# Will this change to a Trainium2 kernel pass its check?

The kernel runs 3 model parts in a row (tinyllama, hgrn, minicpm2) on the 8 cores of one Trainium2 chip. It is written with Tile and Bass and kept as a source tree under src/, which a build step joins into one file. The check builds it, runs it in the instruction-level simulator with the race detector on, and compares the outputs with a reference. The source before the change passes.

## The change

~~~diff
--- a/src/common/boxes.py
+++ b/src/common/boxes.py
@@ -30,6 +30,9 @@
         spare, busy = self.wide[0][(self.turn[0] + 1) % 2], self.wide[1][(self.turn[1] + 1) % 2]
         flat += [spare[0:HALF, 0:n], busy[0:HALF, n // 2 : n + n // 2]]
         return [x.rearrange("p (r f) -> p r f", r=CORES) for x in flat]
+    def spare(self, c):
+        n = CORES * 2 * WIDTH
+        return self.hid[:, c * n : (c + 1) * n].rearrange("p (r j t) -> p r j t", r=CORES, j=2)
     def hidden(self, first, tiles):
         lo, n = first * CORES * WIDTH, tiles * CORES * WIDTH
         return self.hid[:, lo : lo + n].rearrange("p (r i t) -> p r i t", r=CORES, i=tiles)
--- a/src/common/glu.py
+++ b/src/common/glu.py
@@ -15,31 +15,32 @@
             self.banks = [self.kit.bank("acc", [P, 2, t]) for _ in self.tiles]
             self.factors.sums()
         lo, hi = len(self.feed) * n // parts, len(self.feed) * (n + 1) // parts
-        for ps, (first, m) in zip(self.banks, self.tiles):
-            for at, (k, rows, x) in enumerate(self.feed[lo:hi], lo):
+        for ps, first in zip(self.banks, self.tiles):
+            for at, (k, x) in enumerate(self.feed[lo:hi], lo):
                 for half, w in enumerate(self.weights):
-                    nc.tensor.matmul(ps[0:m, half, :], w.at(k, first, m, rows), x, start=at == half == 0, stop=at == len(self.feed) - 1, skip_group_check=True)
+                    done = nc.tensor.matmul(ps[:, half, :], w.at(k, first, P), x, start=at == half == 0, stop=at == len(self.feed) - 1, skip_group_check=True)
         if n == 0:
             self.factors.spread()
+        return done
     def settle(self):
         for i, ps in enumerate(self.banks):
             self.leave(i, ps)
     def tile(self, i):
-        nc, (lo, m), t = self.kit.nc, self.tiles[i], self.hid.shape[-1]
+        nc, lo, t = self.kit.nc, self.tiles[i], self.hid.shape[-1]
         if i == 0:
             self.factors.sums()
         ps = self.kit.bank("acc", [P, 2, t])
         for half, w in enumerate(self.weights):
-            accumulate(nc, ps[0:m, half, :], [(w.at(k, lo, m, rows), x) for k, rows, x in self.feed])
+            accumulate(nc, ps[:, half, :], [(w.at(k, lo, P), x) for k, x in self.feed])
         if i == 0:
             self.factors.spread()
         self.leave(i, ps)
     def leave(self, i, ps):
-        nc, m, t = self.kit.nc, self.tiles[i][1], self.hid.shape[-1]
+        nc, t = self.kit.nc, self.hid.shape[-1]
         both, act = self.kit.glu_work(i)
-        nc.vector.tensor_mul(both[0:m], ps[0:m], self.factors.out[0:m].unsqueeze(1).to_broadcast([m, 2, t]))
-        nc.scalar.activation(act[0:m], both[0:m, 0, :], ACT.Silu)
-        nc.vector.tensor_mul(self.hid[0:m, i, :], act[0:m], both[0:m, 1, :])
+        nc.vector.tensor_mul(both[:], ps[:], self.factors.out[:].unsqueeze(1).to_broadcast([P, 2, t]))
+        nc.scalar.activation(act[:], both[:, 0, :], ACT.Silu)
+        nc.vector.tensor_mul(self.hid[:, i, :], act[:], both[:, 1, :])
         if self.box is not None and i % 2:
             self.kit.line.gather(self.box[:, :, i - 1 : i + 1, :], self.hid[:, i - 1 : i + 1, :])
 class Parts:
@@ -51,7 +52,7 @@
         ps = self.kit.bank("acc", [P, 2, self.hid.shape[-1]])
         for j in range(2):
             col = (2 * s + j) * P
-            self.last = accumulate(self.kit.nc, ps[:, j, :], [(self.w.at(i, col, P, m), self.hid[0:m, i, :]) for i, (_, m) in enumerate(self.tiles)])
+            self.last = accumulate(self.kit.nc, ps[:, j, :], [(self.w.at(i, col, P), self.hid[:, i, :]) for i in range(len(self.tiles))])
         self.evac.copy(self.part[:, s], ps[:])
 def close(kit, got, x1, out):
     nc = kit.nc
@@ -73,11 +74,10 @@
             self.ps = self.kit.bank("acc", [P, 2, t])
         for r in range(self.box.shape[1]):
             for i in range(first, min(first + 2, last)):
-                m = self.tiles[i][1]
                 for j in range(2):
                     begin, end = first == r == i == j == 0, r == self.box.shape[1] - 1 and i == last - 1
-                    lhsT = self.w.at(r * last + i, j * P, P, m)
-                    done = nc.tensor.matmul(self.ps[:, j, :], lhsT, self.box[0:m, r, i, :], start=begin, stop=end, skip_group_check=True)
+                    lhsT = self.w.at(r * last + i, j * P, P)
+                    done = nc.tensor.matmul(self.ps[:, j, :], lhsT, self.box[:, r, i, :], start=begin, stop=end, skip_group_check=True)
                     self.arrived.setdefault(first // 2, done)
     def leave(self):
         self.kit.nc.vector.tensor_add(self.out, self.ps[:], self.x1)
--- a/src/common/weights.py
+++ b/src/common/weights.py
@@ -12,9 +12,9 @@
         self.ranges = part_sizes(k, parts)
         self.tiles = tiles or [kit.take(f"{name}.{i}") for i in range(parts)]
         self.place = {kk: (i, kk - a) for i, (a, b) in enumerate(self.ranges) for kk in range(a, b)}
-    def at(self, k, lo, n, p=P):
+    def at(self, k, lo, n):
         i, kk = self.place[k]
-        return self.tiles[i][0:p, kk, lo : lo + n]
+        return self.tiles[i][:, kk, lo : lo + n]
     def loads(self, *sources):
         out = []
         for tile, (a, b) in zip(self.tiles, self.ranges):
--- a/src/hgrn/config.py
+++ b/src/hgrn/config.py
@@ -6,7 +6,7 @@
 CH = 192
 CT = 96
 HID = 512
-HID_TILES = tuple((i * 128, 128) for i in range(4))
+HID_TILES = (0, 128, 256, 384)
 SHIFT = 1.5
 SHARDS = {
     "hgrn_w_y": (None, ALL),
--- a/src/hgrn/ffn.py
+++ b/src/hgrn/ffn.py
@@ -14,7 +14,7 @@
     gx_all, ss_all = kit.kept["h_feed"][c]
     rstd, hid = kit.take(f"h_rstd{c}"), kit.take(f"h_hid{c}")
     factors = norms.Factors(kit, ss_all[0:OWNERS, :], kit.take(f"h_rstd_col{c}"), rstd, D)
-    feed = [(k, P, gx_all[:, k // 2, k % 2, :]) for k in range(KT)]
+    feed = [(k, gx_all[:, k // 2, k % 2, :]) for k in range(KT)]
     return glu.GateUp(kit, feed, kit.kept["h_w_gu"], HID_TILES, factors, hid, box(kit, c))
 def box(kit, c):
     return kit.boxes.hidden(c * len(HID_TILES), len(HID_TILES))
--- a/src/schedule.py
+++ b/src/schedule.py
@@ -80,22 +80,25 @@
     push(h_project.loads(kit) + h_oproj.loads(kit), after=down.last)
 def second_layer(kit):
     push = kit.stream.push
-    up = t_ffn.gate_up(kit, 1).steps()
-    steps.run(up[:3])
+    up = t_ffn.gate_up(kit, 1)
+    wave = up.wave_steps(4)
+    steps.run(wave[:1])
     mark = t_ffn.close(kit, 0)
     h_enter.send(kit, 0)
-    steps.run(up[3:4])
+    push(h_ffn.loads(kit), after=mark)
+    steps.run(wave[1:2])
     h_enter.send_sums(kit, 0)
-    push(h_ffn.loads(kit), after=mark)
-    steps.run(up[4:])
+    steps.run(wave[2:])
+    push(m_cache.key_loads(kit) + m_qkv.loads(kit) + h_ffn.down_loads(kit))
+    ahead = h_project.steps(kit, 0)
+    steps.run(ahead[:4])
     down = t_ffn.down(kit, 1)
     steps.run(down.steps())
     t_ffn.deal(kit, 1)
-    push(m_cache.key_loads(kit) + m_qkv.loads(kit) + h_ffn.down_loads(kit))
-    steps.run(h_project.steps(kit, 0))
+    steps.run(ahead[4:])
+    h_oproj.send(kit, 0)
     t_ffn.close(kit, 1)
     h_enter.send(kit, 1)
-    h_oproj.send(kit, 0)
     h_oproj.run(kit, 0)
     h_enter.send_sums(kit, 1)
     m_cache.turn_keys(kit, Evac(kit.nc), range(0, 3))
@@ -117,14 +120,12 @@
     push = kit.stream.push
     push(m_oproj.loads(kit) + m_ffn.loads(kit), after=m_qkv.run(kit))
     m_attention.scores(kit)
-    for c in range(COUNT):
-        for i in range(2):
-            done.store(c, i, toks[0][c], kit.outs[0])
+    for layer, out in enumerate(kit.outs[:2]):
+        for c in range(COUNT):
+            for i in range(2):
+                done.store(c, i, toks[layer][c], out)
     m_attention.mix(kit)
     m_oproj.run(kit)
-    for c in range(COUNT):
-        for i in range(2):
-            done.store(c, i, toks[1][c], kit.outs[1])
     m_ffn.run(kit)
     m_close.run(kit)
 
--- a/src/tinyllama/config.py
+++ b/src/tinyllama/config.py
@@ -5,7 +5,8 @@
 E = 64
 HID = 704
 OWN = 256
-HID_TILES = ((0, 128), (128, 128), (256, 128), (384, 128), (512, 128), (640, 64))
+HID_TILES = (0, 128, 256, 384, 512, HID - 128)
+REPEATED = 64
 TILES = 3
 SCALE = 0.125
 GU_PARTS = 4
--- a/src/tinyllama/ffn.py
+++ b/src/tinyllama/ffn.py
@@ -3,27 +3,29 @@
 from src.common.stream import Load
 from src.common.types import CORES, P
 from src.common.weights import Weights, rows, zipped
-from src.tinyllama.config import D, GU_PARTS, HID_TILES, KT
+from src.tinyllama.config import D, GU_PARTS, HID, HID_TILES, KT, REPEATED
 def loads(kit):
     kit.kept["t_w_gu"] = pair = [Weights(kit, f"t_w_{name}", KT, GU_PARTS) for name in ("gate", "up")]
     return zipped(*[w.loads((0, rows(kit.ins[f"tinyllama_w_{name}"]))) for w, name in zip(pair, ("gate", "up"))])
 def down_loads(kit):
     kit.kept["t_w_down"] = w = Weights(kit, "t_w_down", len(HID_TILES), len(HID_TILES))
-    src = kit.ins["tinyllama_w_down"]
-    return [Load(tile, ((tile[0:m, 0, :], src[lo : lo + m, :]),)) for tile, (lo, m) in zip(w.tiles, HID_TILES)]
+    src, last = kit.ins["tinyllama_w_down"], w.tiles[-1]
+    kit.nc.gpsimd.memset(last[0:REPEATED], 0.0)
+    loads = [Load(tile, ((tile[:, 0, :], src[lo : lo + P, :]),)) for tile, lo in zip(w.tiles, HID_TILES[:-1])]
+    return loads + [Load(last, ((last[REPEATED:P, 0, :], src[HID - P + REPEATED : HID, :]),))]
 def gate_up(kit, c):
     gx_all, ss_all = kit.kept["t_feed"][c]
     rstd, hid = kit.take(f"t_rstd{c}"), kit.take(f"t_hid{c}")
     factors = norms.Factors(kit, ss_all, kit.take(f"t_rstd_col{c}"), rstd, D)
-    feed = [(2 * r + j, P, gx_all[:, r, j, :]) for r in range(CORES) for j in range(2)]
+    feed = [(2 * r + j, gx_all[:, r, j, :]) for r in range(CORES) for j in range(2)]
     kit.kept.setdefault("t_hid", []).append(hid)
     return glu.GateUp(kit, feed, kit.kept["t_w_gu"], HID_TILES, factors, hid)
 def down(kit, c):
-    part = kit.kept["t_part"] = kit.take(f"t_part{c}")
+    part = kit.kept["t_part"] = kit.boxes.spare(c)
     return glu.Parts(kit, kit.kept["t_hid"][c], kit.kept["t_w_down"], HID_TILES, part, Evac(kit.nc))
 def deal(kit, c):
     got = kit.boxes.next(c)
-    kit.line.scatter(got, kit.kept.pop("t_part")[:])
+    kit.line.scatter(got, kit.kept.pop("t_part"))
     kit.kept.setdefault("t_got", []).append(got)
 def close(kit, c):
     y = kit.take(f"t_y{c}")
--- a/src/tinyllama/plan.py
+++ b/src/tinyllama/plan.py
@@ -1,7 +1,7 @@
 from src.common import weights
 from src.common.arena import Buf, each
 from src.common.chunks import HALF, HALVES, TOKENS, WIDTH
-from src.common.types import BF16, CORES, F32, P
+from src.common.types import BF16, F32, P
 from src.tinyllama.config import D, E, GU_PARTS, HEADS, HID, HID_TILES, KT, OWN, TILES
 PLAN = [
     *[Buf(f"t_x{j}", (P, D), BF16, "start", "start") for j in range(TILES)],
@@ -37,7 +37,6 @@
     *weights.bufs("t_w_gate", KT, HID, GU_PARTS, "start", "t_ffn1"),
     *weights.bufs("t_w_up", KT, HID, GU_PARTS, "start", "t_ffn1"),
     *weights.bufs("t_w_down", len(HID_TILES), D, len(HID_TILES), "start", "h_project"),
-    *each("t_part", (P, CORES, 2, WIDTH), BF16, "t_ffn", "h_project"),
     *each("t_hid", (P, len(HID_TILES), WIDTH), BF16, "t_ffn", "h_project"),
     *each("t_y", (P, 2, WIDTH), BF16, "t_ffn", "m_close"),
 ]
~~~

## Review

The diff adds a spare method to src/common/boxes.py that hands out slices of self.hid. This read asks how hid, wide and the turns are allocated there and which other methods hand out the same columns.

~~~text
$ cat -n src/common/boxes.py | sed -n '1,60p'
1	from src.common.arena import Buf
2	from src.common.chunks import COUNT, HALF, WIDTH
3	from src.common.types import BF16, CORES, F32, P
4	HID_TILES = 8
5	PLAN = [
6	    *[Buf(f"box{c}{i}", (P, CORES * 2 * WIDTH), BF16, "start", "end") for c in range(COUNT) for i in range(2)],
7	    *[Buf(f"row_box{c}{i}", (CORES, WIDTH), F32, "start", "end") for c in range(COUNT) for i in range(2)],
8	    Buf("hid_box", (P, CORES * HID_TILES * WIDTH), BF16, "start", "end"),
9	]
10	class Boxes:
11	    def __init__(self, arena):
12	        self.wide = [[arena.take(f"box{c}{i}") for i in range(2)] for c in range(COUNT)]
13	        self.rows = [[arena.take(f"row_box{c}{i}") for i in range(2)] for c in range(COUNT)]
14	        self.hid = arena.take("hid_box")
15	        self.turn, self.row_turn = [0] * COUNT, [0] * COUNT
16	    def all(self):
17	        pairs = [box for kind in (self.wide, self.rows) for pair in kind for box in pair]
18	        return [box[:] for box in (*pairs, self.hid)]
19	    def next(self, c, width=WIDTH, parts=2):
20	        box = self.wide[c][self.turn[c] % 2]
21	        self.turn[c] += 1
22	        return box[:, 0 : CORES * parts * width].rearrange("p (r j t) -> p r j t", r=CORES, j=parts)
23	    def next_row(self, c):
24	        box = self.rows[c][self.row_turn[c] % 2]
25	        self.row_turn[c] += 1
26	        return box[:]
27	    def outputs(self):
28	        n = CORES * 2 * P
29	        flat = [self.hid[0:HALF, i * n : (i + 1) * n] for i in range(CORES * HID_TILES * WIDTH // n)]
30	        spare, busy = self.wide[0][(self.turn[0] + 1) % 2], self.wide[1][(self.turn[1] + 1) % 2]
31	        flat += [spare[0:HALF, 0:n], busy[0:HALF, n // 2 : n + n // 2]]
32	        return [x.rearrange("p (r f) -> p r f", r=CORES) for x in flat]
33	    def hidden(self, first, tiles):
34	        lo, n = first * CORES * WIDTH, tiles * CORES * WIDTH
35	        return self.hid[:, lo : lo + n].rearrange("p (r i t) -> p r i t", r=CORES, i=tiles)
~~~

The diff reorders second_layer in src/schedule.py and moves weight loads earlier. This read asks what order of stages stands before second_layer in the source that passes.

~~~text
$ cat -n src/schedule.py | sed -n '1,80p'
1	from src.common import boxes, consts, outputs, steps, workspace
2	from src.common.arena import Arena
3	from src.common.banks import Banks
4	from src.common.chunks import COUNT
5	from src.common.evac import Evac
6	from src.common.exchange import Line
7	from src.common.kit import Kit
8	from src.common.outputs import Outputs
9	from src.common.stream import Stream
10	from src.common.types import PE, POOL
11	from src.hgrn import enter as h_enter
12	from src.hgrn import ffn as h_ffn
13	from src.hgrn import oproj as h_oproj
14	from src.hgrn import plan as h_plan
15	from src.hgrn import project as h_project
16	from src.hgrn import vectors as h_vectors
17	from src.minicpm2 import attention as m_attention
18	from src.minicpm2 import cache as m_cache
19	from src.minicpm2 import close as m_close
20	from src.minicpm2 import ffn as m_ffn
21	from src.minicpm2 import oproj as m_oproj
22	from src.minicpm2 import plan as m_plan
23	from src.minicpm2 import qkv as m_qkv
24	from src.minicpm2 import setup as m_setup
25	from src.tinyllama import attention as t_attention
26	from src.tinyllama import embed as t_embed
27	from src.tinyllama import ffn as t_ffn
28	from src.tinyllama import oproj as t_oproj
29	from src.tinyllama import plan as t_plan
30	from src.tinyllama import qkv as t_qkv
31	from src.tinyllama import vectors as t_vectors
32	def run(tc, ins, outs):
33	    plan = [*consts.PLAN, *workspace.PLAN, *boxes.PLAN, *outputs.PLAN, *t_plan.PLAN, *h_plan.PLAN, *m_plan.PLAN]
34	    with tc.sbuf_pool(name="arena", bufs=1) as sbuf, tc.psum_pool(name="banks", bufs=1) as psum:
35	        arena = Arena(sbuf, plan)
36	        mail = boxes.Boxes(arena)
37	        kit = Kit(tc, tc.nc, ins, outs, arena, Banks(psum), Stream(tc), mail, Line(tc, mail.all()))
38	        with tc.manual_schedule(engines={PE, POOL}):
39	            first_loads(kit)
40	            first_layer(kit)
41	            second_layer(kit)
42	            third_layer(kit)
43	def first_loads(kit):
44	    push = kit.stream.push
45	    push(t_embed.loads(kit))
46	    kit.start()
47	    t_embed.small_loads(kit)
48	    push(t_qkv.loads(kit))
49	    kit.find_core()
50	    push(t_oproj.loads(kit))
51	def first_layer(kit):
52	    push = kit.stream.push
53	    t_embed.run(kit)
54	    t_qkv.double_key(kit)
55	    t_qkv.run(kit)
56	    late = t_ffn.loads(kit)
57	    push(late[:6])
58	    t_vectors.add(kit)
59	    h_vectors.add(kit)
60	    m_setup.vectors(kit)
61	    t_attention.start(kit)
62	    t_attention.scores(kit, 0)
63	    t_attention.scores(kit, 1)
64	    t_attention.mix(kit, 0)
65	    t_attention.scores(kit, 2)
66	    t_attention.mix(kit, 1)
67	    t_oproj.send(kit, 0)
68	    t_attention.mix(kit, 2)
69	    t_oproj.send(kit, 1)
70	    kit.vectors.finish()
71	    h_project.biases(kit)
72	    m_setup.matrices(kit)
73	    for c in range(COUNT):
74	        mark = t_oproj.run(kit, c)
75	    push(late[6:] + t_ffn.down_loads(kit), after=mark)
76	    steps.run(t_ffn.gate_up(kit, 0).wave_steps(4))
77	    down = t_ffn.down(kit, 0)
78	    steps.run(down.steps())
79	    t_ffn.deal(kit, 0)
80	    push(h_project.loads(kit) + h_oproj.loads(kit), after=down.last)
~~~

Boxes.all hands hid_box and the wide boxes to Line. This read asks how Line orders scatter and gather against earlier local accesses of a box, since t_part now lies in hid_box.

~~~text
$ cat -n src/common/exchange.py | sed -n '1,20p'
1	from src.common.types import CORES
2	CHIP = [list(range(CORES))]
3	MOVES = 48
4	SPREAD = "R p j t -> S p R j t"
5	DEAL = "R p S j t -> S p R j t"
6	ROWS = "R p t -> S (R p) t"
7	class Line:
8	    def __init__(self, tc, boxes):
9	        self.tc = tc
10	        with tc.collective(replica_groups=CHIP, shared_outs=boxes, sems=MOVES, stream="line") as self.cc:
11	            self.cc.wait_entry_barrier(synchronizes=boxes)
12	            self.free = list(self.cc.sems)
13	    def gather(self, dst, src, pattern=SPREAD):
14	        self._move(dst, src, repeat=pattern)
15	    def scatter(self, dst, src, pattern=DEAL):
16	        self._move(dst, src, rearrange=pattern)
17	    def _move(self, dst, src, **form):
18	        sem = self.free.pop(0)
19	        inc = self.cc.remote_dma_broadcast_einops(dst, src, remote_sem=sem, **form)
20	        self.cc.wait_inc(sem, inc, acquire=[dst])
~~~

The diff printed only the start of second_layer and one hunk of third_layer. This read asks for the full order of those two functions before the change.

~~~text
$ cat -n src/schedule.py | sed -n '76,129p'
76	    steps.run(t_ffn.gate_up(kit, 0).wave_steps(4))
77	    down = t_ffn.down(kit, 0)
78	    steps.run(down.steps())
79	    t_ffn.deal(kit, 0)
80	    push(h_project.loads(kit) + h_oproj.loads(kit), after=down.last)
81	def second_layer(kit):
82	    push = kit.stream.push
83	    up = t_ffn.gate_up(kit, 1).steps()
84	    steps.run(up[:3])
85	    mark = t_ffn.close(kit, 0)
86	    h_enter.send(kit, 0)
87	    steps.run(up[3:4])
88	    h_enter.send_sums(kit, 0)
89	    push(h_ffn.loads(kit), after=mark)
90	    steps.run(up[4:])
91	    down = t_ffn.down(kit, 1)
92	    steps.run(down.steps())
93	    t_ffn.deal(kit, 1)
94	    push(m_cache.key_loads(kit) + m_qkv.loads(kit) + h_ffn.down_loads(kit))
95	    steps.run(h_project.steps(kit, 0))
96	    t_ffn.close(kit, 1)
97	    h_enter.send(kit, 1)
98	    h_oproj.send(kit, 0)
99	    h_oproj.run(kit, 0)
100	    h_enter.send_sums(kit, 1)
101	    m_cache.turn_keys(kit, Evac(kit.nc), range(0, 3))
102	    steps.run(h_project.steps(kit, 1))
103	    h_oproj.send(kit, 1)
104	    push(m_cache.value_loads(kit), after=kit.kept["h_arrived"])
105	    steps.run(h_ffn.gate_up(kit, 0).steps())
106	    h_oproj.run(kit, 1)
107	    m_setup.blanks(kit)
108	    m_qkv.double(kit)
109	    m_cache.turn_keys(kit, Evac(kit.nc), range(3, 12))
110	    steps.run(h_ffn.down(kit, 0).steps())
111	    steps.run(h_ffn.gate_up(kit, 1).steps())
112	    steps.run(h_ffn.down(kit, 1).steps())
113	def third_layer(kit):
114	    m_qkv.enter(kit)
115	    done = Outputs(kit)
116	    toks = [[done.turn(layer, c, kit.kept[name][c]) for c in range(COUNT)] for layer, name in enumerate(("t_y", "h_y"))]
117	    push = kit.stream.push
118	    push(m_oproj.loads(kit) + m_ffn.loads(kit), after=m_qkv.run(kit))
119	    m_attention.scores(kit)
120	    for c in range(COUNT):
121	        for i in range(2):
122	            done.store(c, i, toks[0][c], kit.outs[0])
123	    m_attention.mix(kit)
124	    m_oproj.run(kit)
125	    for c in range(COUNT):
126	        for i in range(2):
127	            done.store(c, i, toks[1][c], kit.outs[1])
128	    m_ffn.run(kit)
129	    m_close.run(kit)
~~~

The diff makes second_layer use wave_steps and the banks list of GateUp. This read asks for lines 1 to 80 of src/common/glu.py, with the bank life in wave and steps.

~~~text
$ cat -n src/common/glu.py | sed -n '1,80p'
1	from src.common import norms
2	from src.common.matmul import accumulate
3	from src.common.types import ACT, P
4	class GateUp:
5	    def __init__(self, kit, feed, weights, tiles, factors, hid, box=None):
6	        self.kit, self.feed, self.weights, self.tiles, self.factors, self.hid = kit, feed, weights, tiles, factors, hid
7	        self.box = box
8	    def steps(self):
9	        return [lambda i=i: self.tile(i) for i in range(len(self.tiles))]
10	    def wave_steps(self, parts):
11	        return [*[lambda n=n: self.wave(n, parts) for n in range(parts)], self.settle]
12	    def wave(self, n, parts):
13	        nc, t = self.kit.nc, self.hid.shape[-1]
14	        if n == 0:
15	            self.banks = [self.kit.bank("acc", [P, 2, t]) for _ in self.tiles]
16	            self.factors.sums()
17	        lo, hi = len(self.feed) * n // parts, len(self.feed) * (n + 1) // parts
18	        for ps, (first, m) in zip(self.banks, self.tiles):
19	            for at, (k, rows, x) in enumerate(self.feed[lo:hi], lo):
20	                for half, w in enumerate(self.weights):
21	                    nc.tensor.matmul(ps[0:m, half, :], w.at(k, first, m, rows), x, start=at == half == 0, stop=at == len(self.feed) - 1, skip_group_check=True)
22	        if n == 0:
23	            self.factors.spread()
24	    def settle(self):
25	        for i, ps in enumerate(self.banks):
26	            self.leave(i, ps)
27	    def tile(self, i):
28	        nc, (lo, m), t = self.kit.nc, self.tiles[i], self.hid.shape[-1]
29	        if i == 0:
30	            self.factors.sums()
31	        ps = self.kit.bank("acc", [P, 2, t])
32	        for half, w in enumerate(self.weights):
33	            accumulate(nc, ps[0:m, half, :], [(w.at(k, lo, m, rows), x) for k, rows, x in self.feed])
34	        if i == 0:
35	            self.factors.spread()
36	        self.leave(i, ps)
37	    def leave(self, i, ps):
38	        nc, m, t = self.kit.nc, self.tiles[i][1], self.hid.shape[-1]
39	        both, act = self.kit.glu_work(i)
40	        nc.vector.tensor_mul(both[0:m], ps[0:m], self.factors.out[0:m].unsqueeze(1).to_broadcast([m, 2, t]))
41	        nc.scalar.activation(act[0:m], both[0:m, 0, :], ACT.Silu)
42	        nc.vector.tensor_mul(self.hid[0:m, i, :], act[0:m], both[0:m, 1, :])
43	        if self.box is not None and i % 2:
44	            self.kit.line.gather(self.box[:, :, i - 1 : i + 1, :], self.hid[:, i - 1 : i + 1, :])
45	class Parts:
46	    def __init__(self, kit, hid, w_down, tiles, part, evac):
47	        self.kit, self.hid, self.w, self.tiles, self.part, self.evac = kit, hid, w_down, tiles, part, evac
48	    def steps(self):
49	        return [lambda s=s: self.owner(s) for s in range(self.part.shape[1])]
50	    def owner(self, s):
51	        ps = self.kit.bank("acc", [P, 2, self.hid.shape[-1]])
52	        for j in range(2):
53	            col = (2 * s + j) * P
54	            self.last = accumulate(self.kit.nc, ps[:, j, :], [(self.w.at(i, col, P, m), self.hid[0:m, i, :]) for i, (_, m) in enumerate(self.tiles)])
55	        self.evac.copy(self.part[:, s], ps[:])
56	def close(kit, got, x1, out):
57	    nc = kit.nc
58	    ps = kit.bank("acc", list(x1.shape))
59	    for r in range(got.shape[1]):
60	        done = nc.tensor.matmul(ps[:].rearrange("p j t -> p (j t)"), kit.consts.ident[:], got[:, r].rearrange("p j t -> p (j t)"), start=r == 0, stop=r == got.shape[1] - 1)
61	    nc.vector.tensor_add(out, ps[:], x1)
62	    return done
63	class Down:
64	    def __init__(self, kit, box, w_down, tiles, x1, out):
65	        self.kit, self.box, self.w, self.tiles, self.x1, self.out = kit, box, w_down, tiles, x1, out
66	        self.arrived = {}
67	    def steps(self):
68	        pairs = range(0, len(self.tiles), 2)
69	        return [*[lambda i=i: self.pair(i) for i in pairs], self.leave]
70	    def pair(self, first):
71	        nc, t, last = self.kit.nc, self.out.shape[-1], len(self.tiles)
72	        if first == 0:
73	            self.ps = self.kit.bank("acc", [P, 2, t])
74	        for r in range(self.box.shape[1]):
75	            for i in range(first, min(first + 2, last)):
76	                m = self.tiles[i][1]
77	                for j in range(2):
78	                    begin, end = first == r == i == j == 0, r == self.box.shape[1] - 1 and i == last - 1
79	                    lhsT = self.w.at(r * last + i, j * P, P, m)
80	                    done = nc.tensor.matmul(self.ps[:, j, :], lhsT, self.box[0:m, r, i, :], start=begin, stop=end, skip_group_check=True)
~~~

glu.py showed GateUp.wave taking one acc bank per hidden tile and close taking another acc bank. This read asks how many acc banks exist and how a taken bank is released.

~~~text
$ cat -n src/common/banks.py | sed -n '1,11p'
1	from concourse import mybir
2	BANK_BYTES = 2048
3	RINGS = {"acc": (0, 1, 2, 3, 4, 5), "wide": (0, 2, 4), "tr": (6, 7)}
4	class Banks:
5	    def __init__(self, pool):
6	        self.pool, self.turn, self.count = pool, dict.fromkeys(RINGS, 0), 0
7	    def take(self, ring, shape, dtype=mybir.dt.float32):
8	        bank = RINGS[ring][self.turn[ring] % len(RINGS[ring])]
9	        self.turn[ring] += 1
10	        self.count += 1
11	        return self.pool.tile(list(shape), dtype, name=f"{ring}{self.count}", offset=bank * BANK_BYTES)
~~~

RINGS gives acc six banks, 0 to 5, and the wave of six tiles takes all six before t_ffn.close takes a seventh turn. This docs search asks how a tile placed at an offset over a live tile is ordered or released.

~~~text
$ grep -rnE 'offset=|overlap|releas|deadlock' docs
(library or docs, not printed)
~~~

The glu.close lines take an acc bank and matmul into it. This read asks whether t_ffn.close in src/tinyllama/ffn.py goes through that function and what else the old file does with t_part and t_w_down.

~~~text
$ cat -n src/tinyllama/ffn.py | sed -n '1,31p'
1	from src.common import glu, norms
2	from src.common.evac import Evac
3	from src.common.stream import Load
4	from src.common.types import CORES, P
5	from src.common.weights import Weights, rows, zipped
6	from src.tinyllama.config import D, GU_PARTS, HID_TILES, KT
7	def loads(kit):
8	    kit.kept["t_w_gu"] = pair = [Weights(kit, f"t_w_{name}", KT, GU_PARTS) for name in ("gate", "up")]
9	    return zipped(*[w.loads((0, rows(kit.ins[f"tinyllama_w_{name}"]))) for w, name in zip(pair, ("gate", "up"))])
10	def down_loads(kit):
11	    kit.kept["t_w_down"] = w = Weights(kit, "t_w_down", len(HID_TILES), len(HID_TILES))
12	    src = kit.ins["tinyllama_w_down"]
13	    return [Load(tile, ((tile[0:m, 0, :], src[lo : lo + m, :]),)) for tile, (lo, m) in zip(w.tiles, HID_TILES)]
14	def gate_up(kit, c):
15	    gx_all, ss_all = kit.kept["t_feed"][c]
16	    rstd, hid = kit.take(f"t_rstd{c}"), kit.take(f"t_hid{c}")
17	    factors = norms.Factors(kit, ss_all, kit.take(f"t_rstd_col{c}"), rstd, D)
18	    feed = [(2 * r + j, P, gx_all[:, r, j, :]) for r in range(CORES) for j in range(2)]
19	    kit.kept.setdefault("t_hid", []).append(hid)
20	    return glu.GateUp(kit, feed, kit.kept["t_w_gu"], HID_TILES, factors, hid)
21	def down(kit, c):
22	    part = kit.kept["t_part"] = kit.take(f"t_part{c}")
23	    return glu.Parts(kit, kit.kept["t_hid"][c], kit.kept["t_w_down"], HID_TILES, part, Evac(kit.nc))
24	def deal(kit, c):
25	    got = kit.boxes.next(c)
26	    kit.line.scatter(got, kit.kept.pop("t_part")[:])
27	    kit.kept.setdefault("t_got", []).append(got)
28	def close(kit, c):
29	    y = kit.take(f"t_y{c}")
30	    kit.kept.setdefault("t_y", []).append(y)
31	    return glu.close(kit, kit.kept["t_got"][c], kit.kept["t_x1"][c][:], y[:])
~~~

src/tinyllama/ffn.py line 31 shows t_ffn.close goes through glu.close and its acc bank. The docs search pointed to 02-tile.md lines 29, 48 and 50 for tile offsets. This read asks what happens to an older tile that is used after an overlapping one is taken.

~~~text
$ cat -n docs/trainium-docs/programming-models/02-tile.md | sed -n '26,85p'
(library or docs, not printed)
~~~

The page says overlapping offset tiles may exist and the first write of the newer one waits for the last use of the older one. On those words close waits for wave uses traced later. Besides the acc ring, the t_part alias to hid_box is open: hidden columns are filled by remote gathers of the HGRN feed-forward. This read asks how src/hgrn/ffn.py gathers into hidden.

~~~text
$ cat -n src/hgrn/ffn.py | sed -n '1,24p'
1	from src.common import glu, norms
2	from src.common.stream import Load
3	from src.common.types import CORES, P
4	from src.common.weights import Weights, rows, zipped
5	from src.hgrn.config import D, HID_TILES, KT, OWN, OWNERS
6	def loads(kit):
7	    kit.kept["h_w_gu"] = pair = [Weights(kit, f"h_w_{name}", KT, 1) for name in ("gate", "up")]
8	    return zipped(*[w.loads((0, rows(kit.ins[f"hgrn_w_m{name}"]))) for w, name in zip(pair, ("gate", "up"))])
9	def down_loads(kit):
10	    tile = kit.take("h_w_down.0")
11	    kit.kept["h_w_down"] = Weights(kit, "h_w_down", CORES * len(HID_TILES), 1, [tile])
12	    return [Load(tile, ((tile[:], rows(kit.ins["hgrn_w_mdown"][:, kit.own_clipped(OWN, D)])),))]
13	def gate_up(kit, c):
14	    gx_all, ss_all = kit.kept["h_feed"][c]
15	    rstd, hid = kit.take(f"h_rstd{c}"), kit.take(f"h_hid{c}")
16	    factors = norms.Factors(kit, ss_all[0:OWNERS, :], kit.take(f"h_rstd_col{c}"), rstd, D)
17	    feed = [(k, P, gx_all[:, k // 2, k % 2, :]) for k in range(KT)]
18	    return glu.GateUp(kit, feed, kit.kept["h_w_gu"], HID_TILES, factors, hid, box(kit, c))
19	def box(kit, c):
20	    return kit.boxes.hidden(c * len(HID_TILES), len(HID_TILES))
21	def down(kit, c):
22	    y = kit.take(f"h_y{c}")
23	    kit.kept.setdefault("h_y", []).append(y)
24	    return glu.Down(kit, box(kit, c), kit.kept["h_w_down"], HID_TILES, kit.kept["h_x1"][c][:], y[:])
~~~

For the acc ring it is still open whether PE must keep trace order under manual_schedule. This search asks where the docs explain manual_schedule and the deadlock message.

~~~text
$ grep -rnE 'manual_schedule|done=|Deadlock detected|program order' docs/trainium-docs/programming-models
(library or docs, not printed)
~~~

02-tile.md lines 184 and 206 answer the order question: inside a manual_schedule region that lists PE, PE issues as written, and an instruction there that needs a pool slot freed only by a later one on the same engine stops the compile with a deadlock. The question for the run is whether the closed PE cycle on the acc ring stops the build; the alias point stays open.

## Verdict

1. The change replaces up.steps() for TinyLlama chunk 1 with wave_steps(4), then puts t_ffn.close(kit, 0) between wave 0 and waves 1 to 3.
2. Before, GateUp.tile (glu.py 27-36) took one acc bank, finished its matmuls and read it in leave before the next step, so close on the same ring met no unfinished tile. In first_layer line 76 the wave ran to settle without another acc request.
3. Now wave 0 takes one acc bank for each of six HID_TILES (glu.py 15). RINGS (banks.py 3) has six, so close (ffn.py 31, glu.py 58), the seventh turn, gets the bank of the first wave tile.
4. 02-tile.md line 48: the first write to an overlapping tile waits for the last use of the tiles written earlier there. That use is settle's read, after waves 1 to 3 on PE.
5. schedule.py 38 sets PE to manual order, and 02-tile.md 184 and 206 keep written order. The first matmul of close stands before waves 1 to 3 and waits for what follows them: a cycle, which weighs most.
6. Open: t_part in hid_box columns that later HGRN gathers fill; close(1) standing before them likely orders this. The build likely reports the cycle first.

Forecast: deadlock.

## The check

~~~text
tile_stack_tinyllama_hgrn_minicpm2.py: 46 modules, 1465 lines
E   concourse.bass_interp.DeadlockException: Deadlock detected!
E   Tile h_w_down.0_1454 (needed by I-3242, InstRemoteWaitInc from src/common/stream.py:17) is waiting for a slot of tag 'offset=123392 bytes=16384 bufs=1 align_bytes=32' of pool 'arena' (bufs=1); live tiles on the bytes of that tag's free slots: t_w_gate.1_435, t_w_gate.2_436.
E   Tile m_w_gate.0_2563 (needed by I-3257, InstRemoteWaitInc from src/common/stream.py:17) is waiting for a slot of tag 'offset=68608 bytes=11520 bufs=1 align_bytes=32' of pool 'arena' (bufs=1); live tiles on the bytes of that tag's free slots: h_w_o_1163, h_w_up.0_1259.
E   Tile m_w_o_2562 (needed by I-3252, InstRemoteWaitInc from src/common/stream.py:17) is waiting for a slot of tag 'offset=111936 bytes=9216 bufs=1 align_bytes=32' of pool 'arena' (bufs=1); live tiles on the bytes of that tag's free slots: h_w_yuf.0_1162.
E   Tile m_w_once_1453 (needed by I-3237, InstRemoteWaitInc from src/common/stream.py:17) is waiting for a slot of tag 'offset=100416 bytes=7680 bufs=1 align_bytes=32' of pool 'arena' (bufs=1); live tiles on the bytes of that tag's free slots: t_w_down.3_772, t_w_down.4_773, t_w_down.5_774.
E   Tile acc77_1241 (needed by I-1242, InstMatmult from src/common/glu.py:61) is waiting for a slot of tag 'offset=0 bytes=2048 bufs=1 align_bytes=32' of pool 'banks' (bufs=1); all of that tag's slots are held by acc69_1177.
E   Tile m_k_sb.0_1449 (needed by I-3217, InstRemoteWaitInc from src/common/stream.py:17) is waiting for a slot of tag 'offset=168960 bytes=3840 bufs=1 align_bytes=32' of pool 'arena' (bufs=1); live tiles on the bytes of that tag's free slots: t_rstd1_1174.
E   If the tiles on a line above must be live at the same time, raise bufs= for their tag or give some of them another tag.
E   If tiles on the same bytes must be live at the same time, give one of them other bytes, for example with offset= or a larger ring window.
Core 0 deadlocked waiting for tile slot h_w_down.0_1454 (space=SB, bytes=2097152, tag=Some("offset=123392 bytes=16384 bufs=1 align_bytes=32_arena_95")) in I-3242
Core 0 deadlocked waiting for tile slot m_w_gate.0_2563 (space=SB, bytes=1474560, tag=Some("offset=68608 bytes=11520 bufs=1 align_bytes=32_arena_95")) in I-3257
Core 0 deadlocked waiting for tile slot m_w_o_2562 (space=SB, bytes=1179648, tag=Some("offset=111936 bytes=9216 bufs=1 align_bytes=32_arena_95")) in I-3252
Core 0 deadlocked waiting for tile slot m_w_once_1453 (space=SB, bytes=983040, tag=Some("offset=100416 bytes=7680 bufs=1 align_bytes=32_arena_95")) in I-3237
Core 0 deadlocked waiting for tile slot acc77_1241 (space=PSUM, bytes=262144, tag=Some("offset=0 bytes=2048 bufs=1 align_bytes=32_banks_98")) in I-1242
Core 0 deadlocked waiting for tile slot m_k_sb.0_1449 (space=SB, bytes=491520, tag=Some("offset=168960 bytes=3840 bufs=1 align_bytes=32_arena_95")) in I-3217
(cores stuck: [0]; every core's waits and its program are in check.log)
1 failed
~~~

## Finding the cause

The run answered with a deadlock at the build: acc77, needed at src/common/glu.py:61, waits for offset 0 of banks, held by acc69. This read asks which function line 61 lies in after the change, and which lines around the waves take banks.

~~~text
$ cat -n src/common/glu.py | sed -n '12,64p'
12	    def wave(self, n, parts):
13	        nc, t = self.kit.nc, self.hid.shape[-1]
14	        if n == 0:
15	            self.banks = [self.kit.bank("acc", [P, 2, t]) for _ in self.tiles]
16	            self.factors.sums()
17	        lo, hi = len(self.feed) * n // parts, len(self.feed) * (n + 1) // parts
18	        for ps, first in zip(self.banks, self.tiles):
19	            for at, (k, x) in enumerate(self.feed[lo:hi], lo):
20	                for half, w in enumerate(self.weights):
21	                    done = nc.tensor.matmul(ps[:, half, :], w.at(k, first, P), x, start=at == half == 0, stop=at == len(self.feed) - 1, skip_group_check=True)
22	        if n == 0:
23	            self.factors.spread()
24	        return done
25	    def settle(self):
26	        for i, ps in enumerate(self.banks):
27	            self.leave(i, ps)
28	    def tile(self, i):
29	        nc, lo, t = self.kit.nc, self.tiles[i], self.hid.shape[-1]
30	        if i == 0:
31	            self.factors.sums()
32	        ps = self.kit.bank("acc", [P, 2, t])
33	        for half, w in enumerate(self.weights):
34	            accumulate(nc, ps[:, half, :], [(w.at(k, lo, P), x) for k, x in self.feed])
35	        if i == 0:
36	            self.factors.spread()
37	        self.leave(i, ps)
38	    def leave(self, i, ps):
39	        nc, t = self.kit.nc, self.hid.shape[-1]
40	        both, act = self.kit.glu_work(i)
41	        nc.vector.tensor_mul(both[:], ps[:], self.factors.out[:].unsqueeze(1).to_broadcast([P, 2, t]))
42	        nc.scalar.activation(act[:], both[:, 0, :], ACT.Silu)
43	        nc.vector.tensor_mul(self.hid[:, i, :], act[:], both[:, 1, :])
44	        if self.box is not None and i % 2:
45	            self.kit.line.gather(self.box[:, :, i - 1 : i + 1, :], self.hid[:, i - 1 : i + 1, :])
46	class Parts:
47	    def __init__(self, kit, hid, w_down, tiles, part, evac):
48	        self.kit, self.hid, self.w, self.tiles, self.part, self.evac = kit, hid, w_down, tiles, part, evac
49	    def steps(self):
50	        return [lambda s=s: self.owner(s) for s in range(self.part.shape[1])]
51	    def owner(self, s):
52	        ps = self.kit.bank("acc", [P, 2, self.hid.shape[-1]])
53	        for j in range(2):
54	            col = (2 * s + j) * P
55	            self.last = accumulate(self.kit.nc, ps[:, j, :], [(self.w.at(i, col, P), self.hid[:, i, :]) for i in range(len(self.tiles))])
56	        self.evac.copy(self.part[:, s], ps[:])
57	def close(kit, got, x1, out):
58	    nc = kit.nc
59	    ps = kit.bank("acc", list(x1.shape))
60	    for r in range(got.shape[1]):
61	        done = nc.tensor.matmul(ps[:].rearrange("p j t -> p (j t)"), kit.consts.ident[:], got[:, r].rearrange("p j t -> p (j t)"), start=r == 0, stop=r == got.shape[1] - 1)
62	    nc.vector.tensor_add(out, ps[:], x1)
63	    return done
64	class Down:
~~~

banks.py line 3 gives acc banks 0 to 5, while a tr ring of banks 6 and 7 exists. This search asks for every line that takes a tr bank and every call of glu.close, so that moving close to tr can be weighed.

~~~text
$ grep -rnE 'bank\("tr"|glu\.close\(|t_ffn\.close' src
src/minicpm2/attention.py:14:    ps = kit.bank("tr", [P, POS_TILES + 1, HEADS], dtype=BF16)
src/minicpm2/cache.py:20:        ps = kit.bank("tr", [P, POS_TILES, P], dtype=BF16)
src/schedule.py:86:    mark = t_ffn.close(kit, 0)
src/schedule.py:100:    t_ffn.close(kit, 1)
src/common/outputs.py:11:        ps = self.kit.bank("tr", [HALF, HALVES, 2, P], dtype=BF16)
src/common/consts.py:49:        ps = self.kit.bank("tr", [P, P], dtype=BF16)
src/common/rope.py:11:    ps = kit.bank("tr", [P, tiles, P], dtype=BF16)
src/common/norms.py:17:    ps = kit.bank("tr", [1, row.shape[-1]])
src/common/norms.py:26:        ps = kit.bank("tr", [n, parts])
src/common/norms.py:36:    ps = kit.bank("tr", [P, parts * n])
src/tinyllama/attention.py:26:        ps = kit.bank("tr", [P, j + 1, P], dtype=BF16)
src/tinyllama/ffn.py:33:    return glu.close(kit, kit.kept["t_got"][c], kit.kept["t_x1"][c][:], y[:])
~~~

The output also lists SBUF slots such as m_w_once on t_w_down bytes as waiting. This search in check.log asks which instructions stand blocked and what they name, to tell the root wait from the ones that follow it.

~~~text
$ grep -rnE 'I-1242|acc77|acc69|glu.py|waiting|blocked' check.log
2:Core 0, ins I-1243, InstMatmult from src/common/glu.py:61 deadlocked waiting for instruction I-1242, InstMatmult from src/common/glu.py:61 to start in instruction I-1243
3:Core 0, ins I-1244, InstMatmult from src/common/glu.py:61 deadlocked waiting for instruction I-1243, InstMatmult from src/common/glu.py:61 to start in instruction I-1244
4:Core 0, ins I-1245, InstMatmult from src/common/glu.py:61 deadlocked waiting for instruction I-1244, InstMatmult from src/common/glu.py:61 to start in instruction I-1245
5:Core 0, ins I-1246, InstMatmult from src/common/glu.py:61 deadlocked waiting for instruction I-1245, InstMatmult from src/common/glu.py:61 to start in instruction I-1246
6:Core 0, ins I-1247, InstMatmult from src/common/glu.py:61 deadlocked waiting for instruction I-1246, InstMatmult from src/common/glu.py:61 to start in instruction I-1247
7:Core 0, ins I-1248, InstMatmult from src/common/glu.py:61 deadlocked waiting for instruction I-1247, InstMatmult from src/common/glu.py:61 to start in instruction I-1248
8:Core 0, ins I-1249, InstMatmult from src/common/glu.py:61 deadlocked waiting for instruction I-1248, InstMatmult from src/common/glu.py:61 to start in instruction I-1249
9:Core 0, ins I-1250, InstTensorTensor from src/common/glu.py:62 deadlocked waiting for instruction I-1249, InstMatmult from src/common/glu.py:61 to complete in instruction I-1250
10:Core 0, ins I-1253, InstTensorScalarPtr from src/hgrn/enter.py:9 deadlocked waiting for instruction I-1250, InstTensorTensor from src/common/glu.py:62 to complete in instruction I-1253
11:Core 0, ins I-1254, InstTensorScalarPtr from src/hgrn/enter.py:9 deadlocked waiting for instruction I-1250, InstTensorTensor from src/common/glu.py:62 to complete in instruction I-1254
12:Core 0, ins I-1255, InstActivation from src/hgrn/enter.py:10 deadlocked waiting for instruction I-1250, InstTensorTensor from src/common/glu.py:62 to complete in instruction I-1255
13:Core 0, ins I-1256, InstRemoteDMABroadcastHostgenTriggerAnt from src/common/exchange.py:19 deadlocked waiting for instruction I-1253, InstTensorScalarPtr from src/hgrn/enter.py:9 to complete in instruction I-1256
14:Core 0, ins I-1256, InstRemoteDMABroadcastHostgenTriggerAnt from src/common/exchange.py:19 deadlocked waiting for instruction I-1254, InstTensorScalarPtr from src/hgrn/enter.py:9 to complete in instruction I-1256
15:Core 0, ins I-1257, InstRemoteWaitInc from src/common/exchange.py:20 deadlocked waiting for instruction I-1256, InstRemoteDMABroadcastHostgenTriggerAnt from src/common/exchange.py:19 to complete in instruction I-1257
16:Core 0, ins I-1261, BassTileCriticalSection from src/common/stream.py:17 deadlocked waiting for instruction I-1249, InstMatmult from src/common/glu.py:61 to complete in instruction I-1261
17:Core 0, ins I-1263, InstRemoteWaitInc from src/common/stream.py:17 deadlocked waiting for instruction I-1261, BassTileCriticalSection from src/common/stream.py:17 to start in instruction I-1263
[cut]
~~~

The m_w_once, m_k_sb and h_w_down loads of the message were moved ahead of t_ffn.down in second_layer. This read asks for the new order there, to see whether those waits form a cycle of their own.

~~~text
$ cat -n src/schedule.py | sed -n '76,132p'
76	    steps.run(t_ffn.gate_up(kit, 0).wave_steps(4))
77	    down = t_ffn.down(kit, 0)
78	    steps.run(down.steps())
79	    t_ffn.deal(kit, 0)
80	    push(h_project.loads(kit) + h_oproj.loads(kit), after=down.last)
81	def second_layer(kit):
82	    push = kit.stream.push
83	    up = t_ffn.gate_up(kit, 1)
84	    wave = up.wave_steps(4)
85	    steps.run(wave[:1])
86	    mark = t_ffn.close(kit, 0)
87	    h_enter.send(kit, 0)
88	    push(h_ffn.loads(kit), after=mark)
89	    steps.run(wave[1:2])
90	    h_enter.send_sums(kit, 0)
91	    steps.run(wave[2:])
92	    push(m_cache.key_loads(kit) + m_qkv.loads(kit) + h_ffn.down_loads(kit))
93	    ahead = h_project.steps(kit, 0)
94	    steps.run(ahead[:4])
95	    down = t_ffn.down(kit, 1)
96	    steps.run(down.steps())
97	    t_ffn.deal(kit, 1)
98	    steps.run(ahead[4:])
99	    h_oproj.send(kit, 0)
100	    t_ffn.close(kit, 1)
101	    h_enter.send(kit, 1)
102	    h_oproj.run(kit, 0)
103	    h_enter.send_sums(kit, 1)
104	    m_cache.turn_keys(kit, Evac(kit.nc), range(0, 3))
105	    steps.run(h_project.steps(kit, 1))
106	    h_oproj.send(kit, 1)
107	    push(m_cache.value_loads(kit), after=kit.kept["h_arrived"])
108	    steps.run(h_ffn.gate_up(kit, 0).steps())
109	    h_oproj.run(kit, 1)
110	    m_setup.blanks(kit)
111	    m_qkv.double(kit)
112	    m_cache.turn_keys(kit, Evac(kit.nc), range(3, 12))
113	    steps.run(h_ffn.down(kit, 0).steps())
114	    steps.run(h_ffn.gate_up(kit, 1).steps())
115	    steps.run(h_ffn.down(kit, 1).steps())
116	def third_layer(kit):
117	    m_qkv.enter(kit)
118	    done = Outputs(kit)
119	    toks = [[done.turn(layer, c, kit.kept[name][c]) for c in range(COUNT)] for layer, name in enumerate(("t_y", "h_y"))]
120	    push = kit.stream.push
121	    push(m_oproj.loads(kit) + m_ffn.loads(kit), after=m_qkv.run(kit))
122	    m_attention.scores(kit)
123	    for layer, out in enumerate(kit.outs[:2]):
124	        for c in range(COUNT):
125	            for i in range(2):
126	                done.store(c, i, toks[layer][c], out)
127	    m_attention.mix(kit)
128	    m_oproj.run(kit)
129	    m_ffn.run(kit)
130	    m_close.run(kit)
~~~

check.log lines 2 to 28 show the root: the close matmuls wait for I-1242, and I-1268 of the next wave waits for I-1249 of close. h_project steps now also precede t_ffn.down, so this read asks for the HGRN buffer epochs that may share bytes with t_w_down or t_hid.

~~~text
$ cat -n src/hgrn/plan.py | sed -n '1,30p'
1	from src.common import weights
2	from src.common.arena import Buf, each
3	from src.common.chunks import HALF, HALVES, WIDTH
4	from src.common.types import BF16, CORES, F32, P
5	from src.hgrn.config import CH, CT, D, HID, HID_TILES, KT, OWN
6	SCRATCH = ("pre", "side", "keep", "lose", "feed")
7	PLAN = [
8	    *weights.bufs("h_w_yuf", KT, 3 * CH, 1, "t_attend", "h_mix"),
9	    Buf("h_w_o", (CT, 2 * CORES, OWN), BF16, "t_attend", "h_ffn"),
10	    *weights.bufs("h_w_gate", KT, HID, 1, "t_attend", "h_ffn"),
11	    *weights.bufs("h_w_up", KT, HID, 1, "t_attend", "h_ffn"),
12	    *weights.bufs("h_w_down", CORES * len(HID_TILES), OWN, 1, "h_project", "h_close"),
13	    Buf("h_half_bias", (CT, 2), F32, "start", "h_mix"),
14	    *each("h_gy", (P, 2, WIDTH), BF16, "t_ffn1", "h_mix"),
15	    *each("h_sq0", (P, 2, WIDTH), BF16, "t_ffn1", "h_mix"),
16	    *each("h_ss0", (1, WIDTH), F32, "t_ffn1", "h_mix"),
17	    *each("h_rstd0_col", (HALF, HALVES), F32, "h_project", "h_mix"),
18	    *each("h_rstd0", (P, WIDTH), F32, "h_project", "h_mix"),
19	    *[Buf(f"h_{name}{m}", (CT, 3 if name == "pre" else 1, WIDTH), F32, "h_project", "h_mix") for m in range(2) for name in SCRATCH],
20	    *[b for m in range(2) for b in each(f"h_trail{m}_", (CT, 1, WIDTH), F32, "h_project", "h_mix")],
21	    *each("h_mixT", (CT, 2, WIDTH), BF16, "h_project", "h_mix"),
22	    *each("h_x1", (P, 2, WIDTH), F32, "h_mix", "h_close"),
23	    *each("h_sq", (P, 2, WIDTH), BF16, "h_mix", "h_ffn"),
24	    *each("h_gx", (P, 2, WIDTH), BF16, "h_mix", "h_ffn"),
25	    *each("h_ss", (1, WIDTH), F32, "h_mix", "h_ffn"),
26	    *each("h_rstd_col", (HALF, HALVES), F32, "h_ffn", "h_ffn"),
27	    *each("h_rstd", (P, WIDTH), F32, "h_ffn", "h_ffn"),
28	    *each("h_hid", (P, len(HID_TILES), WIDTH), BF16, "h_ffn", "h_close"),
29	    *each("h_y", (P, 2, WIDTH), BF16, "h_ffn", "m_close"),
30	]
~~~

This read asks until which epochs the TinyLlama buffers of the second layer, such as t_x1, t_rstd and the weights, keep their bytes.

~~~text
$ cat -n src/tinyllama/plan.py | sed -n '20,42p'
20	    *[Buf(f"t_rstd_{name}", (P, TOKENS), F32, "t_qkv", "t_qkv") for name in "kq"],
21	    *[Buf(f"t_raw{m}", (P, TOKENS), BF16, "t_qkv", "t_qkv") for m in range(3)],
22	    *[Buf(f"t_tmp{m}", (P, TOKENS), BF16, "t_qkv", "t_qkv") for m in range(3)],
23	    *[Buf(name, (P, TOKENS), BF16, "t_qkv", "t_attend") for name in ("t_q0", "t_q1", "t_k")],
24	    Buf("t_v", (P, TILES, E), BF16, "t_qkv", "t_attend"),
25	    *[Buf(f"t_p{j}", (P, HEADS, (j + 1) * P), BF16, "t_attend", "t_attend") for j in range(TILES)],
26	    *[Buf(f"t_pT{j}", (P, j + 1, HEADS, P), BF16, "t_attend", "t_attend") for j in range(TILES)],
27	    *[Buf(f"t_{name}{j}", (P, HEADS), F32, "t_attend", "t_attend") for j in range(TILES) for name in ("top", "sum")],
28	    *each("t_mixT", (P, 2, WIDTH), BF16, "t_attend", "t_mix"),
29	    *weights.bufs("t_w_o", KT, OWN, 1, "start", "t_mix"),
30	    Buf("t_x_own", (HALF, TOKENS // HALF, OWN), BF16, "start", "t_mix"),
31	    *each("t_x1", (P, 2, WIDTH), F32, "t_mix", "h_project"),
32	    *each("t_sq", (P, 2, WIDTH), BF16, "t_mix", "t_mix"),
33	    *each("t_gx", (P, 2, WIDTH), BF16, "t_mix", "t_ffn"),
34	    *each("t_ss", (1, WIDTH), F32, "t_mix", "t_ffn"),
35	    *each("t_rstd_col", (HALF, HALVES), F32, "t_ffn", "t_ffn1"),
36	    *each("t_rstd", (P, WIDTH), F32, "t_ffn", "t_ffn1"),
37	    *weights.bufs("t_w_gate", KT, HID, GU_PARTS, "start", "t_ffn1"),
38	    *weights.bufs("t_w_up", KT, HID, GU_PARTS, "start", "t_ffn1"),
39	    *weights.bufs("t_w_down", len(HID_TILES), D, len(HID_TILES), "start", "h_project"),
40	    *each("t_hid", (P, len(HID_TILES), WIDTH), BF16, "t_ffn", "h_project"),
41	    *each("t_y", (P, 2, WIDTH), BF16, "t_ffn", "m_close"),
42	]
~~~

The key and query weights of MiniCPM2 are also loaded earlier now. This search asks for their birth epochs in src/minicpm2/plan.py, and whether any of them can lie on bytes that t_ffn.down still reads.

~~~text
$ grep -rnE 'bufs\(|Buf\(' src/minicpm2/plan.py
8:    *weights.bufs("m_k_sb", B, POS_TILES * E, CACHE_PARTS, "h_project", "h_ffn"),
9:    Buf("m_v_sb", (P, B, POS_TILES * E), BF16, "h_ffn", "m_attend"),
10:    Buf("m_kT", (P, PAIRS, ROW), BF16, "h_mix", "m_attend"),
11:    Buf("m_w_once", (P, KT, (G + 2) * E), BF16, "h_mix", "h_ffn"),
12:    Buf("m_w_qkv", (P, KT, QKV), BF16, "h_ffn", "m_qkv"),
13:    Buf("m_w_o", (E, G, D), BF16, "h_ffn", "m_mix"),
14:    *weights.bufs("m_w_gate", KT, HID, 1, "h_close", "m_ffn"),
15:    *weights.bufs("m_w_up", KT, HID, 1, "h_close", "m_ffn"),
16:    Buf("m_w_down", (P, HID_TILES, D), BF16, "h_close", "m_ffn"),
17:    Buf("m_rot", (P, P), BF16, "start", "m_qkv"),
18:    Buf("m_pick", (P, E), BF16, "start", "m_mix"),
19:    Buf("m_spread", (B, HEADS), BF16, "start", "m_attend"),
20:    Buf("m_qb", (P, (PAIRS + 1) * HEADS), BF16, "h_ffn", "m_attend"),
21:    Buf("m_sq", (P, KT, B), BF16, "m_qkv", "m_ffn"),
22:    Buf("m_xg", (P, KT, B), F32, "m_qkv", "m_qkv"),
23:    Buf("m_h", (P, KT, B), BF16, "m_qkv", "m_qkv"),
24:    Buf("m_rstd_col", (B, 1), F32, "m_qkv", "m_qkv"),
25:    Buf("m_rstd", (P, B), F32, "m_qkv", "m_qkv"),
26:    Buf("m_raw", (P, G + 1, B), BF16, "m_qkv", "m_qkv"),
27:    Buf("m_v_new", (B, 2, E), BF16, "m_qkv", "m_attend"),
28:    Buf("m_v_rep", (HEADS, P), BF16, "m_qkv", "m_attend"),
29:    Buf("m_p", (HEADS, ROW), BF16, "m_attend", "m_attend"),
30:    Buf("m_top", (HEADS, 1), F32, "m_attend", "m_attend"),
31:    Buf("m_sum", (HEADS, 1), F32, "m_attend", "m_attend"),
32:    Buf("m_pT", (P, POS_TILES + 3, HEADS), BF16, "m_attend", "m_attend"),
33:    Buf("m_diag", (HEADS, 2, HEADS), BF16, "h_ffn", "m_attend"),
34:    Buf("m_halves", (P, HEADS), BF16, "m_attend", "m_mix"),
35:    Buf("m_mix", (E, B, G), BF16, "m_mix", "m_mix"),
36:    Buf("m_part", (P, KT, B), BF16, "m_mix", "m_ffn"),
37:    Buf("m_x1", (P, KT, B), F32, "m_mix", "m_close"),
38:    Buf("m_gx", (P, KT, B), BF16, "m_ffn", "m_ffn"),
39:    Buf("m_sq2", (P, KT, B), BF16, "m_ffn", "m_ffn"),
40:    Buf("m_rstd2", (B, 1), F32, "m_ffn", "m_ffn"),
41:    Buf("m_rstd_t", (P, B), F32, "m_ffn", "m_ffn"),
42:    Buf("m_both", (P, 2, HID_TILES, B), F32, "m_ffn", "m_ffn"),
43:    Buf("m_act", (P, HID_TILES, B), F32, "m_ffn", "m_ffn"),
44:    Buf("m_hid", (P, HID_TILES, B), BF16, "m_ffn", "m_ffn"),
45:    Buf("m_last", (P, KT, B), BF16, "m_ffn", "m_close"),
46:    Buf("m_y", (P, KT, B), BF16, "m_close", "end"),
47:    Buf("m_y_tok", (B, D), BF16, "m_close", "end"),
~~~

The plans answer the question: h_project scratch meets t_w_down and t_hid in the epoch h_project, so their bytes stay apart; m_w_once, born in h_mix, may lie on t_w_down bytes. The check.log lines point to the PE order as root. The question is whether a tr bank for close lifts the cycle.

The message names acc77, needed by I-1242 at glu.py:61 (close), waiting for offset 0 of banks, held by acc69. In second_layer lines 85 and 86 of src/schedule.py, the change runs wave 0 and then t_ffn.close(kit, 0). Wave 0 takes one acc bank for each of six tiles; RINGS gives acc six banks, so close comes round to the bank of the first wave tile, which waves 1 to 3 still write and settle reads. check.log line 28 shows I-1268 of wave 1 waiting for I-1249 of close to start, since PE issues in written order. close waits for the wave and the wave for close. The SBUF slots in the message, such as m_w_once on t_w_down bytes, likely only wait behind this.

~~~diff
--- a/src/common/glu.py
+++ b/src/common/glu.py
@@ -56,7 +56,7 @@
         self.evac.copy(self.part[:, s], ps[:])
 def close(kit, got, x1, out):
     nc = kit.nc
-    ps = kit.bank("acc", list(x1.shape))
+    ps = kit.bank("tr", list(x1.shape))
     for r in range(got.shape[1]):
         done = nc.tensor.matmul(ps[:].rearrange("p j t -> p (j t)"), kit.consts.ident[:], got[:, r].rearrange("p j t -> p (j t)"), start=r == 0, stop=r == got.shape[1] - 1)
     nc.vector.tensor_add(out, ps[:], x1)
~~~

With close on a tr bank, the six wave banks stay with the wave through settle, and the build likely orders PE without a cycle. The check likely passes; the memset and t_part in hid_box are the points left open.

~~~text
tile_stack_tinyllama_hgrn_minicpm2.py: 46 modules, 1465 lines
Relative error of output 0 in the simulator: 4.787e-03
Relative error of output 1 in the simulator: 6.385e-03
Relative error of output 2 in the simulator: 6.166e-03
1 passed
~~~

## Why

In second_layer of src/schedule.py the change runs wave 0 and then t_ffn.close(kit, 0). Wave 0 takes six acc tiles, and RINGS in src/common/banks.py gives acc six banks, so close's acc77 comes round to offset 0 of pool banks, held by acc69. Line 38 of src/schedule.py puts PE in the manual schedule. Waves 1 to 3 are written after close, while close's I-1242 waits for the slot of a tile that those waves still write and settle then reads. The build stopped with this deadlock; changing only close's ring from acc to tr in src/common/glu.py passed.

With PE in written order, the build failed where close took an acc bank between wave 0 and settle of a six-tile wave, and held where no acc bank was requested between them.

Read before the verdict: src/common/boxes.py:1-60, src/schedule.py:1-80, src/common/exchange.py:1-20, src/schedule.py:76-129, src/common/glu.py:1-80, src/common/banks.py:1-11, src/tinyllama/ffn.py:1-31, docs/trainium-docs/programming-models/02-tile.md:26-85, src/hgrn/ffn.py:1-24.
